# Will this change to a Trainium2 kernel pass its check?

The kernel runs 3 model parts in a row (dcn, ernie, nllbd) on the 8 cores of one Trainium2 chip. It is written with Tile and Bass and kept as a source tree under src/, which a build step joins into one file. The check builds it, runs it in the instruction-level simulator with the race detector on, and compares the outputs with a reference. The source before the change passes.

## The change

~~~diff
--- /dev/null
+++ b/src/common/warm.py
@@ -0,0 +1,6 @@
+from concourse import mybir
+def spin(k, bank, n):
+    ps = k.arena.bank(bank, (128, 256), mybir.dt.float32, name="spin")
+    for i in range(n):
+        k.nc.tensor.matmul(ps[:, :128], lhsT=k.ones[:], rhs=k.ident[:], start=True, stop=True)
+
--- a/src/schedule.py
+++ b/src/schedule.py
@@ -1,6 +1,6 @@
 from contextlib import ExitStack
 from concourse import mybir
-from src.common import consts, norms
+from src.common import consts, norms, warm
 from src.common.arena import Arena
 from src.common.exchange import Exchange
 from src.common.kernel import Kernel
@@ -66,6 +66,8 @@
         early, late = ernie_config.EARLY, ernie_config.LATE
         qkv.own(k)
         qkv.peer(k)
+        steps(k.memory)
+        k.stream.release("nllbd.memory")
         attention.values(k, 0)
         rest = other_work(k, late)
         fill = lambda gap: steps(rest, FILL.get(gap, 0))
@@ -74,22 +76,23 @@
         steps(rest)
         store(k, 1, k.done2, k.y1, slice(192, 768))
         k.exchange.finish()
-FILL = {"mo": 4, "x1": 2, "pp": 3, "over": 3}
-FILL |= {"norm a": 2, "m0": 2, "y0": 3, "norm c": 3, "softmax 1": 2, "m1": 4, "y1": 4, "norm m": 4, "hid": 6, "y2": 2}
+FILL = {"mo": 3, "x1": 2, "pp": 3, "over": 4, "norm a": 3, "softmax 0": 1, "m0": 3, "y0": 4}
+FILL |= {"norm c": 4, "softmax 1": 2, "m1": 5, "y1": 5, "norm m": 4, "y2": 2}
 def steps(work, n=None):
     for _ in work if n is None else range(n):
         if n is not None:
             next(work, None)
 def first_layer(k, me, other):
+    warm.spin(k, 7, 36)
     load.turn(k)
     ernie_tables.fetch(k, other, k.nc.scalar)
-    nllbd_tables.fetch(k, k.nc.scalar)
     k.tmp = k.new("dcn.tmp")
     k.dcn_vec.cast()
     k.dcn_vec.add("d3", "n", dcn_config.KT)
     cross.layer(k, 0, [0, 1])
     deep.first(k, 0, [2, 3])
     deep.first(k, 1, [4, 5])
+    nllbd_tables.fetch(k, k.nc.scalar)
     cross.layer(k, 1, [0, 1])
     ernie, nllbd = ernie_plan.loads(k.ins, me), nllbd_plan.loads(k.ins, me)
     memory.fetch(k, k.nc.sync)
@@ -102,8 +105,8 @@
     last.own()
     k.nllbd_vec.cast()
     nllbd_tables.mask(k)
-    steps(memory.run(k, [2, 3]))
-    k.stream.release("nllbd.memory")
+    k.memory = memory.run(k, [2, 3])
+    steps(k.memory, 8)
     ernie_tables.build(k, 6)
     norm.finish(k)
     last.peer()
~~~

## Review

The diff moves the drain of memory.run and the release of nllbd.memory from first_layer to after qkv.peer, moves nllbd_tables.fetch, and adds 36 spin matmuls on bank 7. What order do the phases in src/schedule.py have around these hunks?

~~~text
$ cat -n src/schedule.py | sed -n '1,80p'
1	from contextlib import ExitStack
2	from concourse import mybir
3	from src.common import consts, norms
4	from src.common.arena import Arena
5	from src.common.exchange import Exchange
6	from src.common.kernel import Kernel
7	from src.common.spmd import Core
8	from src.common.stream import CALM, SLOT, Stream
9	from src.dcn import config as dcn_config
10	from src.dcn import cross, deep, load, norm
11	from src.dcn import out as dcn_out
12	from src.dcn import plan as dcn_plan
13	from src.ernie import attention, mlp, oproj, qkv
14	from src.ernie import config as ernie_config
15	from src.ernie import out as ernie_out
16	from src.ernie import plan as ernie_plan
17	from src.ernie import tables as ernie_tables
18	from src.nllbd import config as nllbd_config
19	from src.nllbd import inputs, layer, memory
20	from src.nllbd import plan as nllbd_plan
21	from src.nllbd import tables as nllbd_tables
22	BF16 = mybir.dt.bfloat16
23	ET = mybir.EngineType
24	STAGES = [
25	    *("dcn.load", "dcn.c0", "dcn.d1", "dcn.c1", "dcn.d2", "dcn.d3", "ernie.qkv"),
26	    *("early.attn", "early.mlp", "nllbd.mem", "nllbd.run", "late.attn", "late.mlp"),
27	]
28	BESIDE = {
29	    "late.attn": {"early.attn", "early.mlp", "nllbd.mem", "nllbd.run"},
30	    "late.mlp": {"early.mlp", "nllbd.mem", "nllbd.run"},
31	}
32	RING = 27
33	def buffers():
34	    ring = [("ring", (128, RING * SLOT // 2), BF16, STAGES[0], STAGES[-1])]
35	    fixed = [(n, s, d, STAGES[0], STAGES[-1]) for n, s, d in consts.BUFFERS]
36	    return ring + fixed + dcn_plan.BUFFERS + ernie_plan.BUFFERS + nllbd_plan.BUFFERS
37	def shards():
38	    return dcn_config.shards() | ernie_config.shards() | nllbd_config.shards()
39	def run(tc, ins, outs):
40	    nc = tc.nc
41	    k = Kernel(tc, ins, outs)
42	    with ExitStack() as stack:
43	        k.arena = Arena(tc, STAGES, buffers(), BESIDE)
44	        k.arena.open(stack)
45	        k.y0 = nc.dram_tensor("y0_rank0", [1024, 1024], BF16)
46	        k.y1 = nc.dram_tensor("y1_rank0", [768, 1024], BF16)
47	        landing = dcn_plan.SHARED + ernie_plan.SHARED + nllbd_plan.SHARED
48	        for name in landing:
49	            k.new(name)
50	        shared = [k[n][:] for n in landing] + [k.y0[:, :], k.y1[:, :]]
51	        me, other = Core(nc.sync), Core(nc.scalar)
52	        load.vectors(k, nc.scalar)
53	        load.fetch(k, load.tiles(k), me, nc.sync)
54	        k.stream = Stream(tc, k.arena.sbuf_pool, k.arena.where["ring"], RING, nc.sync)
55	        dcn = dcn_plan.loads(ins, me)
56	        k.stream.follow(dcn[:6])
57	        k.stream.depth = CALM
58	        k.stream.follow(dcn[6:])
59	        consts.build(k)
60	        k.exchange = stack.enter_context(Exchange(tc, sems=48, shared=shared))
61	        norms.load_tables(k)
62	        stages(k, me, other)
63	def stages(k, me, other):
64	    with k.tc.manual_schedule(engines={ET.PE, ET.Activation, ET.DVE, ET.Pool, ET.SP}):
65	        first_layer(k, me, other)
66	        early, late = ernie_config.EARLY, ernie_config.LATE
67	        qkv.own(k)
68	        qkv.peer(k)
69	        attention.values(k, 0)
70	        rest = other_work(k, late)
71	        fill = lambda gap: steps(rest, FILL.get(gap, 0))
72	        front(k, early, fill)
73	        layer.run(k, [4, 5, 6, 7], fill, lambda: stored_early(k))
74	        steps(rest)
75	        store(k, 1, k.done2, k.y1, slice(192, 768))
76	        k.exchange.finish()
77	FILL = {"mo": 4, "x1": 2, "pp": 3, "over": 3}
78	FILL |= {"norm a": 2, "m0": 2, "y0": 3, "norm c": 3, "softmax 1": 2, "m1": 4, "y1": 4, "norm m": 4, "hid": 6, "y2": 2}
79	def steps(work, n=None):
80	    for _ in work if n is None else range(n):
~~~

The lines show qkv.own and qkv.peer after first_layer, and the stages ernie.qkv before nllbd.mem in STAGES. Following memory.run from the diff: what does the rest of first_layer run between it and its end?

~~~text
$ cat -n src/schedule.py | sed -n '79,158p'
79	def steps(work, n=None):
80	    for _ in work if n is None else range(n):
81	        if n is not None:
82	            next(work, None)
83	def first_layer(k, me, other):
84	    load.turn(k)
85	    ernie_tables.fetch(k, other, k.nc.scalar)
86	    nllbd_tables.fetch(k, k.nc.scalar)
87	    k.tmp = k.new("dcn.tmp")
88	    k.dcn_vec.cast()
89	    k.dcn_vec.add("d3", "n", dcn_config.KT)
90	    cross.layer(k, 0, [0, 1])
91	    deep.first(k, 0, [2, 3])
92	    deep.first(k, 1, [4, 5])
93	    cross.layer(k, 1, [0, 1])
94	    ernie, nllbd = ernie_plan.loads(k.ins, me), nllbd_plan.loads(k.ins, me)
95	    memory.fetch(k, k.nc.sync)
96	    k.stream.follow(nllbd[:1] + ernie + nllbd[1:])
97	    deep.second(k, 0, 2)
98	    cross.layer(k, 2, [0, 1])
99	    deep.second(k, 1, 3, lambda: norm.center(k, 6))
100	    norm.variance(k, 7)
101	    last = deep.Third(k, [0, 1, 4, 5])
102	    last.own()
103	    k.nllbd_vec.cast()
104	    nllbd_tables.mask(k)
105	    steps(memory.run(k, [2, 3]))
106	    k.stream.release("nllbd.memory")
107	    ernie_tables.build(k, 6)
108	    norm.finish(k)
109	    last.peer()
110	    norm.output(k, last.acc)
111	def other_work(k, part):
112	    yield from attention.Attention(k, part, [0, 1], [2], [3]).steps()
113	    yield from oproj.run(k, part, [0, 1])
114	    norms.load_tables(k)
115	    oproj.peer(k, part, 2)
116	    yield
117	    yield from mlp.up(k, part, [(2, 3), (0, 1)])
118	    yield from mlp.down(k, part, [[0, 1, 2, 3]] * 2)
119	    ernie_out.turn(k, part, [0, 1])
120	    k.done2 = ernie_out.send(k, part)
121	    k.stream.release(*("ernie." + n for n in ("o", "gate", "up", "down")))
122	    yield
123	def store(k, i, done, gathered, rows):
124	    body = lambda: k.nc.sync.dma_start(out=k.outs[i][rows, :], in_=gathered[rows, :])
125	    k.exchange.on_rank0([(*done, gathered[:, :])], [ET.SP], body)
126	def stored_early(k):
127	    store(k, 0, k.done0, k.y0, slice(0, 1024))
128	    store(k, 1, k.done1, k.y1, slice(0, 192))
129	def front(k, part, fill):
130	    steps(attention.Attention(k, part, [4, 5], [6], [7]).steps())
131	    fill("mo")
132	    steps(oproj.run(k, part, [4]))
133	    fill("x1")
134	    oproj.peer(k, part, 5)
135	    steps(mlp.up(k, part, [(6, 7), (4, 5)]))
136	    steps(mlp.down(k, part, [[6], [7]], lambda: fill("pp")))
137	    ernie_out.turn(k, part, [4])
138	    inputs.hand_over(k, k[part.name + ".out0"])
139	    k.done1 = ernie_out.send(k, part)
140	    steps(dcn_out.send(k, [6, 7]))
~~~

The schedule lines showed the placement of phases. From the name memory.run in the diff: how many steps does the generator yield, and which tiles, banks and exchanges does each step use?

~~~text
$ cat -n src/nllbd/memory.py | sed -n '1,75p'
1	from concourse import mybir
2	from src.common import stream
3	from src.nllbd import config as c
4	from src.nllbd import proj
5	BF16 = mybir.dt.bfloat16
6	def fetch(k, engine):
7	    n = k.new("nllbd.mem.n")
8	    move = n[:], k.ins["nllbd_mem"].rearrange("(t p) f -> p t f", p=128)
9	    stream.fetch(k.tc, engine, k.tc.alloc_semaphore("nllbd_mem"), [move], [n])
10	def run(k, banks):
11	    nc, n, t = k.nc, k["nllbd.mem.n"], k.new("nllbd.mem.t")
12	    for i in range(c.KT):
13	        pt = k.arena.bank(banks[i % 2], (128, c.MEM_TILES, 128), BF16, name="turn")
14	        for j in range(c.MEM_TILES):
15	            nc.tensor.transpose(pt[:, j, :], n[:, j, i :: c.KT], k.ident[:])
16	        (nc.scalar.copy if i % 2 else nc.vector.tensor_copy)(t[:, i, :], pt[:].rearrange("p t n -> p (t n)"))
17	        yield
18	    proj.heads(k, proj.small(k, "ck"), t, "b_ck", k.new("nllbd.ck")[:], banks[0])
19	    yield
20	    proj.rows(k, proj.small(k, "cv"), t, c.MEM_TILES, "b_cv", k.new("nllbd.cv")[:], banks[1])
21	    yield
~~~

The generator yields c.KT times for the turns, then once after heads and once after rows. k.stream.follow puts nllbd[:1] ahead of ernie. From nllbd_plan in the diff: where do nllbd.mem.n, nllbd.mem.t, nllbd.ck, nllbd.cv and the memory chunk of weights live, and until which stage?

~~~text
$ cat -n src/nllbd/plan.py | sed -n '1,75p'
1	from concourse import mybir
2	from src.common.stream import Load, packed
3	from src.nllbd import config as c
4	F32, BF16 = mybir.dt.float32, mybir.dt.bfloat16
5	ALL = (128, c.KT, c.POS)
6	WIDE = (c.POS, 1024)
7	NORMS = ("g_a", "b_a", "g_c", "b_c", "g_m", "b_m")
8	OWN = ("b_q", "b_k", "b_cq", "b_ck", "b_up")
9	BIAS_ROWS = ("b_v", "b_cv", "b_o", "b_co", "b_down")
10	ROWS = 8 * len(NORMS) + 4 + 4
11	SMALL = {"memory": ("ck", "cv"), "small": ("q", "k", "v", "o", "cq", "co")}
12	MEM, RUN = "dcn.d3", "nllbd.run"
13	BUFFERS = [
14	    ("nllbd.vec.raw", (128, ROWS), BF16, "dcn.load", MEM),
15	    ("nllbd.vec.cols", (128, ROWS), F32, "dcn.load", RUN),
16	    ("nllbd.rows", (1, len(BIAS_ROWS), 128), BF16, "dcn.load", RUN),
17	    ("nllbd.tq", (c.POS, 1), F32, "dcn.load", MEM),
18	    ("nllbd.tk", (c.POS, c.POS), F32, "dcn.load", MEM),
19	    ("nllbd.mask", (c.POS, c.POS), BF16, "dcn.load", RUN),
20	    ("nllbd.mem.n", (128, c.MEM_TILES, 1024), BF16, "dcn.c1", MEM),
21	    ("nllbd.mem.t", (128, c.KT, c.MEM), BF16, MEM, MEM),
22	    ("nllbd.ck", (128, c.MEM), BF16, MEM, RUN),
23	    ("nllbd.cv", (128, c.MEM_TILES, c.OWN), BF16, MEM, RUN),
24	    ("nllbd.take", WIDE, BF16, "dcn.load", RUN),
25	    ("nllbd.x1", WIDE, F32, RUN, RUN),
26	    ("nllbd.x2", WIDE, F32, RUN, RUN),
27	    ("nllbd.xn", WIDE, BF16, RUN, RUN),
28	    ("nllbd.bn", (c.POS, 2, 6), F32, RUN, RUN),
29	    ("nllbd.mv", (c.POS, 4), F32, RUN, RUN),
30	    ("nllbd.h", ALL, BF16, RUN, RUN),
31	    ("nllbd.qk", (128, 2, c.POS), BF16, RUN, RUN),
32	    ("nllbd.v", (c.POS, 1, c.OWN), BF16, RUN, RUN),
33	    ("nllbd.p", (c.POS, 2, c.MEM), BF16, RUN, RUN),
34	    ("nllbd.pt", (128, 2, c.MEM_TILES, c.POS), BF16, RUN, RUN),
35	    ("nllbd.st", (c.POS, 4, 2), F32, RUN, RUN),
36	    ("nllbd.tops", (c.POS, 4, 2, 2), F32, RUN, RUN),
37	    ("nllbd.mix", (128, 2, c.POS), BF16, RUN, RUN),
38	    ("nllbd.y", (c.POS, 3, c.OWN), BF16, RUN, RUN),
39	    ("nllbd.hid", (128, 4 * c.POS), BF16, RUN, RUN),
40	    ("nllbd.out", WIDE, BF16, RUN, RUN),
41	]
42	LANDING = [
43	    *((f"nllbd.m{i}", ALL, BF16, "dcn.load", RUN) for i in range(2)),
44	    *((f"nllbd.y{i}", (c.POS, 8, c.OWN), BF16, "dcn.load", RUN) for i in range(3)),
45	    ("nllbd.hall", (128, 8, 4 * c.POS), BF16, "dcn.load", RUN),
46	]
47	BUFFERS += LANDING
48	SHARED = ["nllbd.take", *(name for name, *_ in LANDING)]
49	def loads(ins, core):
50	    w = {n: ins["nllbd_w_" + n] for names in (*SMALL.values(), ("up", "down")) for n in names}
51	    rows = {n: packed(a, c.KT) for n, a in w.items()}
52	    for n in ("o", "co"):
53	        rows[n] = w[n].rearrange("(k p) n -> p k n", p=128)
54	    rows["down"] = w["down"].rearrange("(r p b) n -> p r b n", r=8, b=4)
55	    def several(load):
56	        parts = [(lambda t, i=i: t[:, i], rows[n]) for i, n in enumerate(SMALL[load])]
57	        return Load("nllbd." + load, (len(parts), 8, 128), parts)
58	    up = Load("nllbd.up", (8, c.HIDDEN), [(lambda t: t[:], rows["up"])])
59	    down = Load("nllbd.down", (8, 4, 128), [(lambda t, r=r: t[:, r], rows["down"][:, r]) for r in range(8)])
60	    return [several("memory"), several("small"), up, down]
~~~

k.arena.bank and k.new allocate the tiles of memory.run. From Arena in src/schedule.py: how are stages turned into overlapping addresses, and what makes a new tile wait for the one before it in the same bytes?

~~~text
$ cat -n src/common/arena.py | sed -n '1,80p'
1	from concourse import bass, mybir
2	LIMIT = 207 * 1024
3	BANKS = 8
4	BANK_BYTES = 2048
5	def _size(shape, dtype):
6	    n = mybir.dt.size(dtype)
7	    for d in shape[1:]:
8	        n *= d
9	    return -(-n // 64) * 64
10	class Arena:
11	    def __init__(self, tc, stages, buffers, beside):
12	        self.tc, self.where, self.specs, self.when = tc, {}, {}, {}
13	        place = {name: i for i, name in enumerate(stages)}
14	        for name, shape, dtype, first, last in buffers:
15	            assert name not in self.specs, name
16	            self.specs[name] = (shape, dtype)
17	            used = set(stages[place[first] : place[last] + 1])
18	            self.when[name] = used, used.union(*(beside.get(s, ()) for s in used))
19	        self._place()
20	    def _meet(self, a, b):
21	        (a, near_a), (b, near_b) = self.when[a], self.when[b]
22	        return bool(a & near_b or b & near_a)
23	    def _place(self):
24	        size = {n: _size(*spec) for n, spec in self.specs.items()}
25	        for name in sorted(size, key=lambda n: (-size[n], n)):
26	            at = 0
27	            for lo, hi in sorted((self.where[o], self.where[o] + size[o]) for o in self.where if self._meet(o, name)):
28	                if at + size[name] <= lo:
29	                    break
30	                at = max(at, hi)
31	            self.where[name] = at
32	        self.top = max(self.where[n] + size[n] for n in size)
33	        assert self.top <= LIMIT, f"SBUF plan needs {self.top} bytes per partition: {sorted((-s, n) for n, s in size.items())[:50]}"
34	    def open(self, stack):
35	        self.sbuf_pool = stack.enter_context(self.tc.tile_pool(name="arena", bufs=1))
36	        self.psum_pool = stack.enter_context(self.tc.tile_pool(name="banks", bufs=1, space=bass.MemoryType.PSUM))
37	    def sb(self, name):
38	        shape, dtype = self.specs[name]
39	        return self.sbuf_pool.tile(list(shape), dtype, name=name.replace(".", "_"), offset=self.where[name])
40	    def bank(self, index, shape, dtype=mybir.dt.float32, name="acc"):
41	        assert _size(shape, dtype) <= BANK_BYTES and index < BANKS, (index, shape)
42	        return self.psum_pool.tile(list(shape), dtype, name=name, offset=index * BANK_BYTES)
~~~

The diff moves k.stream.release of nllbd.memory past qkv.own and qkv.peer. From Stream in src/schedule.py: what does the release do to the ring, and must chunks be released in the order of the ring?

~~~text
$ cat -n src/common/stream.py | sed -n '1,80p'
1	import math
2	from concourse import mybir
3	from src.common.spmd import span
4	SLOT = 4 * 1024
5	PIECE, FAST, CALM, SEMS = 2048, 8, 4, 20
6	def pieces(dst, src):
7	    rows, width = dst.shape[1], 2 * math.prod(dst.shape[2:])
8	    n = max(1, PIECE // width)
9	    for at in range(0, rows, n):
10	        to = min(at + n, rows)
11	        yield dst[:, at:to], src[:, at:to]
12	def fetch(tc, engine, sem, moves, tiles):
13	    with tc.tile_critical(done={(sem, 16 * len(moves)): tiles}):
14	        for dst, src in moves:
15	            engine.dma_start(out=dst, in_=src).then_inc(sem, 16)
16	class Load:
17	    def __init__(self, name, shape, parts):
18	        self.name, self.shape, self.parts = name, shape, parts
19	        self.slots = -(-2 * math.prod(shape) // SLOT)
20	class Stream:
21	    def __init__(self, tc, pool, base, slots, engine):
22	        self.tc, self.pool, self.base, self.n, self.engine = tc, pool, base, slots, engine
23	        self.sems = [tc.alloc_semaphore(f"move{i}") for i in range(SEMS)]
24	        self.loads, self.cursor, self.moves, self.depth = [], 0, 0, FAST
25	        self.owner = [None] * slots
26	        self.tiles = {}
27	    def take(self, load):
28	        at = self.cursor if self.cursor + load.slots <= self.n else 0
29	        if any(self.owner[at : at + load.slots]):
30	            return None
31	        self.owner[at : at + load.slots] = [load.name] * load.slots
32	        self.cursor = (at + load.slots) % self.n
33	        name, dtype = "w_" + load.name.replace(".", "_"), mybir.dt.bfloat16
34	        self.tiles[load.name] = self.pool.tile([128, *load.shape], dtype, name=name, offset=self.base + at * SLOT)
35	        return self.tiles[load.name]
36	    def issue(self, load, tile):
37	        moves = [piece for view, src in load.parts for piece in pieces(view(tile), src)]
38	        assert len(moves) + self.depth <= SEMS, load.name
39	        done = {(self.sems[(self.moves + i) % SEMS], 16): [tile] for i in range(len(moves))}
40	        with self.tc.tile_critical(done=done):
41	            for i, (dst, src) in enumerate(moves):
42	                turn, at = divmod(self.moves + i - self.depth, SEMS)
43	                if turn >= 0:
44	                    self.engine.wait_ge(self.sems[at], 16 if i >= self.depth else 16 * (turn + 1))
45	                self.engine.dma_start(out=dst, in_=src).then_inc(self.sems[(self.moves + i) % SEMS], 16)
46	        self.moves += len(moves)
47	    def follow(self, loads):
48	        self.loads += loads
49	        self.pump()
50	    def pump(self):
51	        while self.loads and (tile := self.take(self.loads[0])) is not None:
52	            self.issue(self.loads.pop(0), tile)
53	    def get(self, name):
54	        assert name in self.tiles, f"{name} is not loaded: the ring is too small or out of order"
55	        return self.tiles[name]
56	    def both(self, name):
57	        return self.get(name + ".0"), self.get(name + ".1")
58	    def release(self, *names):
59	        for name in names:
60	            assert name in self.owner, name
61	            self.owner = [None if o == name else o for o in self.owner]
62	        self.pump()
63	def packed(w, n):
64	    return w.rearrange("(p k) c -> p k c", k=n)
65	def halves(name, core, w, half):
66	    n = half // 128
67	    for i, start in enumerate(core.halves(half)):
68	        yield Load(f"{name}.{i}", (n, w.shape[1]), [(lambda t: t[:], packed(w[span(start, half), :], n))])
~~~

The release now comes after qkv.own and qkv.peer. From ernie_plan in src/schedule.py: which ERNIE chunks follow the memory chunk in the ring, how large are they, and where do the ERNIE tiles of the qkv stage live?

~~~text
$ cat -n src/ernie/plan.py | sed -n '1,75p'
1	from concourse import mybir
2	from src.common.stream import Load, halves, packed
3	from src.common.spmd import span
4	from src.ernie import config as c
5	F32, BF16 = mybir.dt.float32, mybir.dt.bfloat16
6	BOTH = (128, 2 * c.KT, c.TOK)
7	QKV, ATTN = "ernie.qkv", "late.attn"
8	BUFFERS = [
9	    ("ernie.vec.raw", (128, 16), BF16, "dcn.load", "dcn.d3"),
10	    ("ernie.vec.cols", (128, 16), F32, "dcn.load", "late.mlp"),
11	    ("ernie.tab.n", (c.TILE, 4, c.DIM // 2), BF16, "dcn.load", "dcn.d3"),
12	    ("ernie.tab.d", (c.TILE, 4, c.DIM), BF16, "dcn.load", "dcn.d3"),
13	    ("ernie.tab", (128, 2, c.TOK), BF16, "dcn.load", QKV),
14	    ("ernie.tabr", (128, 2, c.TOK), F32, QKV, QKV),
15	    ("ernie.turn", (128, 128), BF16, "dcn.load", QKV),
16	    ("ernie.tq", (128, 2), F32, "dcn.load", "dcn.d3"),
17	    ("ernie.tk", (128, 4, c.KEYS), F32, "dcn.load", "dcn.d3"),
18	    ("ernie.mask", (128, 2, 4, c.KEYS), BF16, "dcn.load", ATTN),
19	    ("ernie.sq", BOTH, BF16, QKV, QKV),
20	    ("ernie.r", (128, c.TOK), F32, QKV, QKV),
21	    ("ernie.gx", BOTH, BF16, QKV, QKV),
22	    ("ernie.kv", (128, 2, c.TOK), BF16, QKV, "late.mlp"),
23	    ("ernie.qs", (128, 2, 2, c.TOK), BF16, QKV, QKV),
24	    ("ernie.rope", (128, 2, 2, 2, c.TOK), BF16, QKV, QKV),
25	    ("ernie.kvall", (128, 4, 2, c.TOK), BF16, "dcn.load", ATTN),
26	    ("ernie.vt", (128, c.KEY_TILES, 4, c.KEYS), BF16, QKV, QKV),
27	    ("ernie.v", (128, c.KEY_TILES, c.DIM), BF16, QKV, ATTN),
28	    ("ernie.q", (128, c.UNITS, c.HEADS, c.ROWS), BF16, QKV, ATTN),
29	    ("ernie.st", (128, c.UNITS, 2), F32, QKV, ATTN),
30	    ("ernie.tops", (128, c.UNITS, 2, 2), F32, QKV, ATTN),
31	]
32	SHARED = ["ernie.kvall"]
33	def part_buffers(part):
34	    n, tiles, name = part.n, part.units[0] // 2 + 1, part.name
35	    block = (128, c.KT, n)
36	    attn, rest = name + ".attn", name + ".mlp"
37	    own = [
38	        ("p", (128, 3, tiles, 128), BF16, attn, attn),
39	        ("pt", (128, 2, tiles, 128), BF16, attn, attn),
40	        ("mo", (128, c.HEADS, n), BF16, attn, rest),
41	        ("x1", block, F32, rest, rest),
42	        ("x1o", block, BF16, rest, rest),
43	        ("gx", (128, 2 * c.KT, 2, n), BF16, rest, rest),
44	        ("sq", (128, 2 * c.KT, 2, n), BF16, rest, rest),
45	        ("r", (128, 2 * n), F32, rest, rest),
46	        ("act", (128, 2, 3, part.group, 2 * n), BF16, rest, rest),
47	        ("hid", (128, c.MT, 2 * n), BF16, rest, rest),
48	        ("part", (128, 2, 2, c.KT, n), BF16, rest, rest),
49	        ("yo", block, BF16, rest, rest),
50	        *((f"out{i}", (rows, c.HALF), BF16, rest, rest) for i, rows in enumerate(part.tiles)),
51	    ]
52	    landing = [("mp", (128, c.HEADS, n), BF16), ("x1p", (128, 3, c.KT, n), BF16), ("pp", (128, 4, c.KT, n), BF16)]
53	    own += [(s, shape, d, "dcn.load", rest) for s, shape, d in landing]
54	    return [(f"{name}.{s}", *spec) for s, *spec in own]
55	BUFFERS += part_buffers(c.EARLY) + part_buffers(c.LATE)
56	SHARED += [f"{p.name}.{s}" for p in (c.EARLY, c.LATE) for s in ("mp", "x1p", "pp")]
57	def loads(ins, core):
58	    w = {n: ins[f"ernie_w_{n}"] for n in ("q", "k", "v", "o", "gate", "up", "down")}
59	    own_first = list(enumerate(core.halves(c.HALF)))
60	    def rows(n, start):
61	        return packed(w[n][span(start, c.HALF), :], c.KT)
62	    kv = [(lambda t, h=h, i=i: t[:, h, i], rows(n, start)) for h, start in own_first for i, n in enumerate(("k", "v"))]
63	    out = [Load("ernie.kv", (2, 2, c.KT, c.DIM), kv), *halves("ernie.q", core, w["q"], c.HALF)]
64	    heads = [
65	        (lambda t, h=h: t[:, h * c.HEADS : (h + 1) * c.HEADS], w["o"][span(start, 1024), :].rearrange("(k p) n -> p k n", p=128))
66	        for h, start in enumerate(core.halves(1024))
67	    ]
68	    out.append(Load("ernie.o", (2 * c.HEADS, c.HALF), heads))
69	    for n in ("gate", "up"):
70	        parts = [(lambda t, h=h: t[:, h * c.KT : (h + 1) * c.KT], rows(n, start)) for h, start in own_first]
71	        out.append(Load("ernie." + n, (2 * c.KT, c.HIDDEN), parts))
72	    return out + [Load("ernie.down", (c.MT, 1024), [(lambda t: t[:], packed(w["down"], c.MT))])]
~~~

qkv.own and qkv.peer now run between the eighth step of memory.run and its end. From their calls in src/schedule.py: which banks, tiles and releases do they use?

~~~text
$ cat -n src/ernie/qkv.py | sed -n '1,75p'
1	from concourse import mybir
2	from src.common import norms
3	from src.common.matmul import Accumulators, blocked, project
4	from src.ernie import config as c
5	F32 = mybir.dt.float32
6	ALU = mybir.AluOpType
7	KV, STAT, Q, ROT = 4, 5, (6, 7, 0, 1), (2, 3)
8	def own(k):
9	    k.new("ernie.gx"), k.new("ernie.sq")
10	    _scaled(k, 0, k["dcn.yo"][:, :, 64:])
11	    k.kv_acc = Accumulators(k, [KV], c.TOK, 2)
12	    k.q_acc = [Accumulators(k, [b], c.TOK, 2) for b in Q]
13	    _project(k, 0)
14	def _scaled(k, half, x):
15	    gx, sq = (k[n][:, half * c.KT : (half + 1) * c.KT, :] for n in ("ernie.gx", "ernie.sq"))
16	    norms.gain_and_square(k, x, gx, sq, lambda i: k.ernie_vec.col("g_a", half * c.KT + i))
17	def _project(k, half, kv=True, q=range(4)):
18	    first = half * c.KT
19	    how = dict(first=half == 0, last=half == 1)
20	    gx = k["ernie.gx"][:, first : first + c.KT]
21	    if kv:
22	        w = k.stream.get("ernie.kv")[:, half].rearrange("p m k c -> p k m c")
23	        project(k, k.kv_acc, range(2), [(w, 0, gx, c.KT)], **how)
24	    for g in q:
25	        w = blocked(k.stream.get(f"ernie.q.{half}")[:])
26	        project(k, k.q_acc[g], range(2), [(w, 0, gx, c.KT)], column=2 * g, **how)
27	def peer(k):
28	    nc = k.nc
29	    _scaled(k, 1, k["dcn.yp"][:])
30	    _project(k, 1, q=())
31	    r, tab = k.new("ernie.r"), k.new("ernie.tabr")
32	    ps = norms.column_sums(k, STAT, [k["ernie.sq"][:]], c.TOK)
33	    norms.rstd(k, r[:], ps[:], c.EPS, scale=1.0 / (2 * c.HALF))
34	    nc.vector.tensor_tensor(tab[:], k["ernie.tab"][:], norms.over(r[:], 2), op=ALU.mult)
35	    kv, copies, tmp = k.new("ernie.kv"), k.new("ernie.qs"), k.new("ernie.rope")
36	    nc.vector.tensor_tensor(kv[:, 1, :], k.kv_acc(1), r[:], op=ALU.mult)
37	    rope(k, kv[:, 0:1, :], k.kv_acc.tiles[0][:, 0:1, :], copies[:, 1, 0:1], tmp[:, 1, :, 0:1], ROT[1])
38	    k.stream.release("ernie.kv")
39	    kvall = k["ernie.kvall"]
40	    k.exchange.gather_half(lambda pair: kvall[:, pair], kv[:])
41	    q = k.new("ernie.q")
42	    for g in range(4):
43	        _project(k, 1, kv=False, q=(g,))
44	        out = q[:, :, 2 * g : 2 * g + 2, :].rearrange("p s h n -> p h s n")
45	        rope(k, out, k.q_acc[g].tiles[0][:], copies[:, g % 2], tmp[:, g % 2], ROT[g % 2])
46	    k.stream.release("ernie.q.0", "ernie.q.1")
47	def rope(k, out, raw, copy, tmp, bank):
48	    nc, tab, n = k.nc, k["ernie.tabr"], raw.shape[1]
49	    cos, sin = (norms.over(tab[:, i, :], n) for i in range(2))
50	    nc.scalar.copy(copy, raw)
51	    rot = k.arena.bank(bank, (128, n, c.TOK), F32, name="rot")
52	    for i in range(n):
53	        nc.tensor.matmul(rot[:, i, :], lhsT=k["ernie.turn"][:], rhs=copy[:, i, :], start=i == 0, stop=i == n - 1)
54	    a, b = tmp[:, 0], tmp[:, 1]
55	    nc.vector.tensor_tensor(a, raw, cos, op=ALU.mult)
56	    nc.vector.tensor_tensor(b, rot[:], sin, op=ALU.mult)
57	    if len(out.shape) == 4:
58	        a, b = (x.rearrange("p h (s n) -> p h s n", n=c.ROWS) for x in (a, b))
59	    nc.vector.tensor_tensor(out, a, b, op=ALU.add)
~~~

These lines showed nllbd.mem.t placed for stage dcn.d3 alone, while qkv.own and peer make tiles of stage ernie.qkv before heads and rows read nllbd.mem.t. Further hazards: the ring slot held through qkv, bank 7 under spin, banks 2 and 3, the moved nllbd_tables.fetch, new FILL counts. Which values do the configs give for the shapes and sizes?

~~~text
$ grep -rnE '^(KT|MT|TOK|POS|OWN|MEM|MEM_TILES|HIDDEN|DIM|HALF|KEYS|KEY_TILES|TILE|TILES|UNITS|HEADS|ROWS|EARLY|LATE|N|D|F|B|G|[A-Z][A-Z_0-9]*(, [A-Z][A-Z_0-9]*)*) = .*[0-9]|BUFFERS = |class Part|Part\(' src
src/ernie/config.py:2:STRIDE = 4
src/ernie/config.py:3:TOK = 192
src/ernie/config.py:4:TILE = 96
src/ernie/config.py:5:HALF = 512
src/ernie/config.py:6:KT = HALF // 128
src/ernie/config.py:7:HEADS = 8
src/ernie/config.py:8:DIM = 128
src/ernie/config.py:9:ROWS = 16
src/ernie/config.py:11:KEYS = 32
src/ernie/config.py:13:HIDDEN = 768
src/ernie/config.py:14:MT = HIDDEN // 128
src/ernie/config.py:15:SCALE = 0.088388348
src/ernie/config.py:16:EPS = 1e-6
src/ernie/config.py:17:NEG = -(2.0**30)
src/ernie/config.py:19:class Part:
src/ernie/config.py:31:EARLY = Part("early", 0, 48, 3, (48,))
src/ernie/config.py:32:LATE = Part("late", 48, 144, 1, (72, 72))
src/ernie/tables.py:7:F32, BF16 = mybir.dt.float32, mybir.dt.bfloat16
src/ernie/plan.py:5:F32, BF16 = mybir.dt.float32, mybir.dt.bfloat16
src/ernie/plan.py:6:BOTH = (128, 2 * c.KT, c.TOK)
src/ernie/plan.py:8:BUFFERS = [
src/ernie/attention.py:4:F32, BF16 = mybir.dt.float32, mybir.dt.bfloat16
src/ernie/qkv.py:5:F32 = mybir.dt.float32
src/ernie/qkv.py:7:KV, STAT, Q, ROT = 4, 5, (6, 7, 0, 1), (2, 3)
src/ernie/out.py:3:BF16 = mybir.dt.bfloat16
src/nllbd/proj.py:5:F32 = mybir.dt.float32
src/nllbd/config.py:1:POS = 96
src/nllbd/config.py:2:PART = POS // 2
src/nllbd/config.py:3:KT = 8
src/nllbd/config.py:4:DIM = 64
src/nllbd/config.py:5:HEADS = 2
src/nllbd/config.py:7:MEM = 384
src/nllbd/config.py:8:MEM_TILES = MEM // 128
src/nllbd/config.py:9:HIDDEN = 512
src/nllbd/config.py:10:SCALE = 0.125
src/nllbd/config.py:11:EPS = 1e-5
src/nllbd/config.py:12:NEG = -(2.0**30)
src/nllbd/inputs.py:6:HALVES = (slice(0, 512), slice(512, 1024))
src/nllbd/plan.py:4:F32, BF16 = mybir.dt.float32, mybir.dt.bfloat16
src/nllbd/plan.py:5:ALL = (128, c.KT, c.POS)
(76 lines in all)
~~~

Arena._place in src/common/arena.py places by size, largest first, and lets tiles of stages that do not meet share bytes. From dcn_plan.BUFFERS in src/schedule.py: which sizes and stages do the DCN tiles have, and which DCN loads lie in the ring ahead of nllbd.memory?

~~~text
$ cat -n src/dcn/plan.py | sed -n '1,75p'
1	from concourse import mybir
2	from src.common.stream import halves
3	from src.dcn import config as c
4	F32, BF16 = mybir.dt.float32, mybir.dt.bfloat16
5	BLOCK = (128, c.KT, c.ROWS)
6	BUFFERS = [
7	    ("dcn.n0", (c.LEAD, 2, c.HALF), BF16, "dcn.load", "dcn.load"),
8	    ("dcn.n1", (c.NEXT, 2, c.HALF), BF16, "dcn.load", "dcn.load"),
9	    ("dcn.n2", (c.NEXT, 2, c.HALF), BF16, "dcn.load", "dcn.load"),
10	    ("dcn.vec.raw", (128, 36), BF16, "dcn.load", "dcn.load"),
11	    ("dcn.vec.cols", (128, 36), F32, "dcn.load", "dcn.d3"),
12	    ("dcn.x0o", BLOCK, BF16, "dcn.load", "dcn.d2"),
13	    ("dcn.x0p", BLOCK, BF16, "dcn.load", "dcn.d2"),
14	    ("dcn.x1o", BLOCK, BF16, "dcn.c0", "dcn.d2"),
15	    ("dcn.x1p", BLOCK, BF16, "dcn.load", "dcn.c1"),
16	    ("dcn.x2o", BLOCK, BF16, "dcn.c1", "dcn.d2"),
17	    ("dcn.x2p", BLOCK, BF16, "dcn.load", "dcn.d2"),
18	    ("dcn.x3o", BLOCK, BF16, "dcn.d2", "dcn.d2"),
19	    ("dcn.h1o", (128, 2 * c.KT, c.ROWS), BF16, "dcn.d1", "dcn.d3"),
20	    ("dcn.h1p", (128, 2 * c.KT, c.ROWS), BF16, "dcn.load", "dcn.d2"),
21	    ("dcn.h2o", BLOCK, BF16, "dcn.d2", "ernie.qkv"),
22	    ("dcn.h2p", BLOCK, BF16, "dcn.load", "dcn.d3"),
23	    ("dcn.tmp", (128, 2, c.ROWS), BF16, "dcn.load", "dcn.d2"),
24	    ("dcn.cen", BLOCK, BF16, "dcn.d2", "dcn.d3"),
25	    ("dcn.sq", BLOCK, BF16, "dcn.d2", "dcn.d2"),
26	    ("dcn.stat.o", (128, 2, c.ROWS), F32, "dcn.d2", "ernie.qkv"),
27	    ("dcn.stat.p", (128, 2, c.ROWS), F32, "dcn.load", "dcn.d3"),
28	    ("dcn.work", BLOCK, F32, "dcn.d3", "dcn.d3"),
29	    ("dcn.t", BLOCK, BF16, "dcn.d3", "dcn.d3"),
30	    ("dcn.ab", (128, 2, c.ROWS), BF16, "dcn.d3", "dcn.d3"),
31	    ("dcn.small", (128, 3, c.ROWS), F32, "dcn.d3", "dcn.d3"),
32	    ("dcn.yo", BLOCK, BF16, "dcn.d3", "late.mlp"),
33	    ("dcn.yp", (128, c.KT, 2 * c.NEXT), BF16, "dcn.load", "ernie.qkv"),
34	    ("dcn.out0", (c.LEAD, c.HALF), BF16, "late.attn", "late.attn"),
35	    ("dcn.out1", (c.NEXT, c.HALF), BF16, "late.attn", "late.attn"),
36	    ("dcn.out2", (c.NEXT, c.HALF), BF16, "late.attn", "late.attn"),
37	]
38	SHARED = ["dcn.x1p", "dcn.x2p", "dcn.h1p", "dcn.h2p", "dcn.stat.p", "dcn.yp"]
39	def loads(ins, core):
40	    sizes = {"d2": 2 * c.HALF}
41	    names = ("c0", "d1", "c1", "d2", "c2", "d3")
42	    return [load for n in names for load in halves("dcn." + n, core, ins["dcn_w_" + n], sizes.get(n, c.HALF))]
~~~

The configs give KT 8 and MEM 384, so nllbd.mem.t takes 8*384*2 = 6144 bytes; ernie.sq and ernie.gx take 8*192*2 = 3072 each. Sizes of dcn.small and others stay partly open. Where does the library decide what an overlapping tile in a pool does to the older one and to later reads of it?

~~~text
$ grep -rnE 'overlap.*(tile|release|slot)|released|(tile|slot).*(overlap|deadlock)|[Dd]eadlock' lib/concourse
(library or docs, not printed)
~~~

The grep pointed to lib/concourse/tile_scheduler.py lines 126-146, where a frame with work parked for good raises an exception that can list slot waits; it does not yet say when an older tile gives up its bytes. What do the pages in docs say about a tile slot reused while the older tile still has later readers?

~~~text
$ grep -rnE 'last (use|read|access|reader)|same (bytes|offset|slot)|offset=|[Dd]eadlock|program order.*tile|use.after|manual_schedule' docs
(library or docs, not printed)
~~~

The docs grep pointed to docs/trainium-docs/programming-models/02-tile.md lines 48 and 206: where tiles are placed with offset=, Tile holds back the first write of one until every tile written before it on those bytes has been used for the last time; and in a manual_schedule region the compile ends in a deadlock when the slot that an instruction needs is freed by nothing but an instruction written later on the same engine. What does the check do with the ernie.qkv tiles likely laid on nllbd.mem.t?

## Verdict

1. The change runs 8 steps of memory.run (KT 8: the turns into nllbd.mem.t) in first_layer and leaves proj.heads and proj.rows, which take nllbd.mem.t, until after qkv.own and qkv.peer.
2. Before, both ran ahead of qkv, in stage dcn.d3. nllbd/plan.py line 21 reserves nllbd.mem.t (8*384*2 = 6144 bytes) for dcn.d3 alone. ernie.sq and ernie.gx (8*192*2 = 3072 bytes each, ernie/plan.py lines 19-21) belong to ernie.qkv alone, so arena.py lines 20-31 may put them on its bytes. Sizes in printed lines make an overlap with ernie.sq likely; the full placement was not printed.
3. qkv.own lines 9-13 make these tiles and fill their first half, and PE projects from gx. By the page on tile offsets, the first write of a tile placed with offset= is held back until every tile written before it on those bytes has been used for the last time. Those uses now include the late proj.heads and proj.rows, likely on PE, behind qkv matmuls in the manual order of schedule.py line 64; line 32 of qkv.py sums ernie.sq. The waits then close a cycle.
4. nllbd.mem.n is read by the 8 turns only within memory.run; its reads stay before qkv. nllbd.ck and nllbd.cv last until nllbd.run.
5. Open, weighed lower: the ring slot kept through qkv (stream.py line 29), bank 7 under spin, banks 2 and 3 shared with ROT, the later nllbd_tables.fetch, the FILL counts.
6. The risk that weighs most is step 3: Tile likely refuses the cycle.

Forecast: deadlock.

## The check

~~~text
tile_stack_dcn_ernie_nllbd.py: 38 modules, 1416 lines
E   concourse.bass_interp.DeadlockException: Deadlock detected!
E   Tile ernie_sq_2093 (needed by I-2098, InstTensorTensor from src/common/norms.py:19) is waiting for a slot of tag 'offset=122880 bytes=3072 bufs=1 align_bytes=32' of pool 'arena' (bufs=1); live tiles on the bytes of that tag's free slots: nllbd_mem_t_1830.
E   If tiles on the same bytes must be live at the same time, give one of them other bytes, for example with offset= or a larger ring window.
Core 0 deadlocked waiting for tile slot ernie_sq_2093 (space=SB, bytes=393216, tag=Some("offset=122880 bytes=3072 bufs=1 align_bytes=32_arena_95")) in I-2098
(cores stuck: [0]; every core's waits and its program are in check.log)
1 failed
~~~

## Finding the cause

The check showed that ernie.sq, needed at src/common/norms.py line 19, waits for the bytes of nllbd.mem.t. From proj.heads and proj.rows in src/nllbd/memory.py lines 18-20: do they read nllbd.mem.t, on which engine, and do they use any further tile whose stages end before ernie.qkv?

~~~text
$ cat -n src/nllbd/proj.py | sed -n '1,60p'
1	from concourse import mybir
2	from src.common.matmul import Accumulators, blocked, project
3	from src.nllbd import config as c
4	from src.nllbd import plan
5	F32 = mybir.dt.float32
6	ACT = mybir.ActivationFunctionType
7	ALU = mybir.AluOpType
8	def small(k, name):
9	    load = next(load for load, names in plan.SMALL.items() if name in names)
10	    return k.stream.get("nllbd." + load)[:, plan.SMALL[load].index(name)]
11	def heads(k, w, x, bias, out, bank):
12	    acc = Accumulators(k, [bank], x.shape[2], 1)
13	    project(k, acc, [0], [(blocked(w), 0, x, c.KT)])
14	    k.nc.scalar.activation(out, acc(0), ACT.Identity, bias=k.nllbd_vec.col(bias))
15	def rows(k, w, x, tiles, bias, out, bank):
16	    nc, blocks = k.nc, x.shape[1]
17	    n = x.shape[2] // tiles
18	    ps = k.arena.bank(bank, (n, tiles, c.OWN), F32, name="rows")
19	    row = k["nllbd.rows"][:, plan.BIAS_ROWS.index(bias), :]
20	    for t in range(tiles):
21	        nc.tensor.matmul(ps[:, t, :], lhsT=k.ones[0:1, :n], rhs=row, start=t == 0, stop=False)
22	        for i in range(blocks):
23	            stop = t == tiles - 1 and i == blocks - 1
24	            nc.tensor.matmul(ps[:, t, :], lhsT=x[:, i, t * n : (t + 1) * n], rhs=w[:, i, :], start=False, stop=stop)
25	    nc.scalar.copy(out, ps[:])
26	def output(k, step, w, x, bias, old, new, bank, fill):
27	    y, landed = k["nllbd.y"][:, step, :], k[f"nllbd.y{step}"]
28	    rows(k, w, x, 1, bias, y.rearrange("p (t n) -> p t n", t=1), bank)
29	    k.exchange.gather_all(landed[:], y)
30	    fill(f"y{step}")
31	    landed = landed[:].rearrange("p r n -> p (r n)")
32	    for cols in (slice(0, 512), slice(512, 1024)):
33	        k.nc.vector.tensor_tensor(new[:, cols], old[:, cols], landed[:, cols], op=ALU.add)
~~~

The check names src/common/norms.py line 19 as the instruction that needs ernie.sq. Which function holds that line, and is it the one that qkv.own reaches through _scaled?

~~~text
$ cat -n src/common/norms.py | sed -n '1,45p'
1	from concourse import mybir
2	ALU = mybir.AluOpType
3	ACT = mybir.ActivationFunctionType
4	TABLES = "natural_log_exp_and_others"
5	def load_tables(k):
6	    k.nc.scalar.preload_act_table_set(TABLES)
7	def rstd(k, out, var, eps, scale=1.0):
8	    k.nc.scalar.activation(out, var, ACT.Ln, bias=k.eps[eps][: out.shape[0], :], scale=scale)
9	    k.nc.scalar.activation(out, out, ACT.Exp, scale=-0.5)
10	def column_sums(k, bank, parts, width):
11	    ps = k.arena.bank(bank, (128, width), name="stat")
12	    blocks = [p[:, i, :] for p in parts for i in range(p.shape[1])]
13	    for i, x in enumerate(blocks):
14	        k.nc.tensor.matmul(ps[:], lhsT=k.ones[:], rhs=x, start=i == 0, stop=i == len(blocks) - 1)
15	    return ps
16	def gain_and_square(k, x, gx, sq, cols):
17	    for i in range(x.shape[1]):
18	        k.nc.vector.tensor_scalar(gx[:, i, :], x[:, i, :], cols(i), None, op0=ALU.mult)
19	    k.nc.vector.tensor_tensor(sq, x, x, op=ALU.mult)
20	def over(ap, n):
21	    return ap.rearrange("p (o w) -> p o w", o=1).broadcast_to([ap.shape[0], n, ap.shape[1]])
~~~

src/nllbd/proj.py line 24 reads x, here nllbd.mem.t, in nc.tensor matmuls; besides it rows reads nllbd.rows, and heads a nllbd_vec column. norms.py line 19, in gain_and_square, writes the squares that qkv.own asks for through _scaled. Does the check pass once nllbd.mem.t is reserved through ernie.qkv?

The message names ernie_sq waiting at norms.py line 19 for bytes on which nllbd_mem_t is live, at offset 122880. plan.py line 21 of src/nllbd reserves nllbd.mem.t for dcn.d3 alone, so the arena gives its bytes also to ernie.sq of stage ernie.qkv. The change replaced the full drain of memory.run in first_layer by steps(k.memory, 8), which runs only the 8 turns; proj.heads and proj.rows, which still take nllbd.mem.t, follow qkv.peer. The DVE write of ernie.sq needs these reads to be over, while on PE they stand, by the manual order, behind column_sums of qkv.peer, whose matmuls read ernie.sq. That is a cycle. The line that set it off is the moved steps(k.memory), written after qkv.peer(k).

~~~diff
--- a/src/nllbd/plan.py
+++ b/src/nllbd/plan.py
@@ -18,7 +18,7 @@
     ("nllbd.tk", (c.POS, c.POS), F32, "dcn.load", MEM),
     ("nllbd.mask", (c.POS, c.POS), BF16, "dcn.load", RUN),
     ("nllbd.mem.n", (128, c.MEM_TILES, 1024), BF16, "dcn.c1", MEM),
-    ("nllbd.mem.t", (128, c.KT, c.MEM), BF16, MEM, MEM),
+    ("nllbd.mem.t", (128, c.KT, c.MEM), BF16, MEM, "ernie.qkv"),
     ("nllbd.ck", (128, c.MEM), BF16, MEM, RUN),
     ("nllbd.cv", (128, c.MEM_TILES, c.OWN), BF16, MEM, RUN),
     ("nllbd.take", WIDE, BF16, "dcn.load", RUN),
~~~

The arena gives nllbd.mem.t bytes that no ernie.qkv tile shares, so the build gets past the write of ernie.sq. The SBUF plan likely stays within its limit of 207 * 1024 bytes, and the check likely passes; the open points on banks and FILL counts have not been seen to fail.

~~~text
tile_stack_dcn_ernie_nllbd.py: 38 modules, 1416 lines
Relative error of output 0 in the simulator: 4.282e-03
Relative error of output 1 in the simulator: 5.282e-03
Relative error of output 2 in the simulator: 6.229e-03
1 passed
~~~

## Why

src/nllbd/plan.py line 21 reserved nllbd.mem.t for dcn.d3 alone, and the arena laid ernie.sq on bytes of it. The change left proj.heads and proj.rows, whose PE matmuls read nllbd.mem.t, until after qkv.peer. The DVE write of ernie.sq at src/common/norms.py line 19 waited for bytes on which nllbd_mem_t was live, while those reads stood on PE behind the matmuls of qkv.peer, among them column_sums over ernie.sq. With the reservation extended to ernie.qkv as the one edit, the check passed. That bears out the clash of shared bytes and late reads; the runs do not isolate which matmuls of qkv.peer closed the cycle.

In these runs, nllbd.mem.t reserved for dcn.d3 alone held with memory.run drained before qkv.own and failed with its last two steps after qkv.peer; those late steps held once the reservation reached ernie.qkv.

Read before the verdict: src/schedule.py:1-80, src/schedule.py:79-158, src/nllbd/memory.py:1-75, src/nllbd/plan.py:1-75, src/common/arena.py:1-80, src/common/stream.py:1-80, src/ernie/plan.py:1-75, src/ernie/qkv.py:1-75, src/dcn/plan.py:1-75.
